# Will this change to a Trainium2 kernel pass its check?

The kernel runs 3 model parts in a row (fnetb, mingru, cerebras) on the 8 cores of one Trainium2 chip. It is written with Tile and Bass and kept as a source tree under src/, which a build step joins into one file. The check builds it, runs it in the instruction-level simulator with the race detector on, and compares the outputs with a reference. The source before the change passes.

## The change

~~~diff
--- a/src/common/exchange.py
+++ b/src/common/exchange.py
@@ -67,6 +67,9 @@
             for tick in await_:
                 G.wait_ge(tick.sem, 8)
         return self.arms(send, landed if await_ else None)
+    def swap(self, arrived, theirs, mine):
+        send = lambda arm, rank: sum(self.transfer(arm, r, arrived, theirs(rank % 2), mine(r)) for r in (rank, rank ^ 1))
+        return self.arms(send, lambda rank: self.core.POOL.wait_ge(arrived.sem, 32))
     def calm_down(self):
         self.arms(lambda arm, rank: 0, lambda rank: self.core.POOL.nop().then_inc(self.calm.sem, 1) if rank else None)
     def to_root(self, i, theirs, mine):
--- a/src/schedule.py
+++ b/src/schedule.py
@@ -25,14 +25,15 @@
         gated_part(c)
         attention(c, hand_over(c))
         dense_part(c)
-    stores = [(outs[i][256 * n : 256 * n + 256, :], part[:, :]) for i, parts in enumerate(c.parts) for n, part in enumerate(parts)]
-    for some in (stores[:1], stores[1:7], stores[7:], [(outs[2][:, :], c.third[:, :])]):
+    wide = lambda ap: ap.rearrange("(a b) d -> a (b d)", b=4)
+    stores = [(wide(outs[i][256 * n : 256 * n + 256, :]), wide(part[:, :])) for i, parts in enumerate(c.parts) for n, part in enumerate(parts)]
+    for some in (stores[:6], stores[6:], [(outs[2][:, :], c.third[:, :])]):
         store(c, some)
 def store(c, pairs):
     for arm in c.tc.SwitchCoreId([mybir.EngineType.SP], n=128):
         if arm.logical % 8 == 0:
             for out, source in pairs:
-                c.SP.dma_start(out=out, in_=source, max_dma_last_dim=1536)
+                c.SP.dma_start(out=out, in_=source)
 def send_rows(c, i):
     v = c.links.to_root(i, lambda r: c.parts[i][r // 2][128 * (r % 2) : 128 * (r % 2) + 128, :], c.mem["keep"][:])
     c.rows_sent = (c.pool, v)
@@ -85,10 +86,10 @@
     mem = c.mem
     summed = sums.receive(c, 1)
     c.stream.pump()
-    c.keys.flip("aaaa")
+    c.keys.flip("a")
     assert fnetb.EPS == mingru.EPS == consts.EPS
     kept = finish.rows(c, norm.stats(c, norm.halves(c), fnetb.EPS, True, summed, quick=True))
-    c.keys.flip("aaaa")
+    c.keys.flip("aaaaaa")
     counted = finish.mean_square(c, kept)
     c.keys.flip("a")
     warm(c, 20)
@@ -108,7 +109,7 @@
     c.stream.pump()
     c.late = Late(c.ACT, c.rank_on_act)
     prepared = trail.prepare(c, sided)
-    c.keys.flip("aaaaaa")
+    c.keys.flip("aaaaaaa")
     received = carry.receive(c)
     c.keys.flip("aaaa")
     counts = trail.trail(c, carry.combine(c, received), prepared)
@@ -144,7 +145,8 @@
     wait(c.POOL, *counted[0])
     stat = c.mem["stat"][:, 0:4]
     v = c.links.fan_out(c.links.stats, c.mem["stat_in"][:, 0:4], lambda r: of(stat, r), (c.links.rows, c.links.stats))
-    c.sliced = c.links.fan_out(c.links.slices, c.mem["x_slice"][:], lambda r: keep[:, 192 * (r % 4) : 192 * (r % 4) + 192], (c.links.slices,))
+    x_slice, row_in = c.mem["x_slice"], c.mem["row_in"]
+    c.sliced = c.links.swap(c.links.slices, lambda h: x_slice[64 * h : 64 * h + 64, :], lambda r: row_in[:, 192 * (r % 4) : 192 * (r % 4) + 192])
     c.holds(c.pool, *c.names("keep", "row_in", "x_slice", "stat", "stat_in"))
     c.holds(c.dve, keep)
     return v
@@ -173,17 +175,16 @@
     mixed = mix.cached(c, ready)
     preload(c, F.Gelu_apprx_tanh)
     mix.exchange(c, mixed)
-    c.holds(c.pool, c.parts[0][0])
 def dense_part(c):
     output.exchange(c, output.project(c))
-    c.holds(c.pool, *c.parts[0][1:], *c.parts[1][:3])
+    c.holds(c.pool, *c.parts[0], *c.parts[1][:2])
     c.links.calm_down()
     c.stream.pump()
     warm(c, 90)
     ready = widen.flip(c, widen.normalize(c))
     warm(c, 20)
     dense.up(c, ready)
-    c.holds(c.pool, c.parts[1][3])
+    c.holds(c.pool, *c.parts[1][2:])
     warm(c, 24)
     last.finish(c, dense.down(c), c.third)
 
~~~

## Review

The diff adds a method swap to src/common/exchange.py next to fan_out and calm_down, built on transfer and arms with a wait for 32 on arrived.sem. What do transfer, arms and fan_out do with queues, counts and receivers, and how many increments does each core get from them?

~~~text
$ cat -n src/common/exchange.py | sed -n '1,80p'
1	from concourse.libnrt import PhysicalAddress
2	from concourse.replica_groups import get_dma_mask_from_physical, logical_to_physical_core_id
3	from src.common.tick import Tick, wait
4	ARMS = 128
5	def route(arm, rank):
6	    there = PhysicalAddress.from_phys(logical_to_physical_core_id(arm.logical - arm.logical % 8 + rank))
7	    return dict(pid=there.pnc, routing_id=there.rid, dma_engine_mask=get_dma_mask_from_physical(arm.pa.phys, there.phys))
8	def engines(to):
9	    return bin(to["dma_engine_mask"]).count("1")
10	def share_out(arm, rank):
11	    to, narrow = route(arm, rank), min(route(arm, r)["dma_engine_mask"] for r in range(8))
12	    if to["dma_engine_mask"] != narrow:
13	        to["dma_engine_mask"] &= ~narrow
14	    assert engines(to) == 8, to
15	    return to
16	class Links:
17	    def __init__(self, core):
18	        tick = lambda name: Tick(core.tc, name, fresh=True)
19	        self.core = core
20	        self.sent, self.lent, self.cast, self.read = (tick(n) for n in ("sent", "lent", "cast", "read"))
21	        self.pair, self.shared = ([tick(f"{n}{e}") for e in range(4)] for n in ("pair", "shared"))
22	        self.ends, self.mix, self.x = (tick(n) for n in ("ends_in", "mix_in", "x_in"))
23	        self.hidden = [tick(f"hidden_in{n}") for n in range(4)]
24	        self.rows, self.stats, self.slices = (tick(n) for n in ("rows_in", "stats_in", "slices_in"))
25	        self.calm = tick("calm")
26	        self.hello = tick("hello")
27	        self.root = [tick(f"root{i}") for i in range(3)]
28	        self.reads = dict.fromkeys(range(8), 0)
29	        self.waited = dict.fromkeys(range(8), 0)
30	    def to_pair(self, arrived, read, theirs, mine):
31	        c = self.core
32	        for arm in c.POOL.switch_core_id(n=ARMS):
33	            c.POOL.remote_dma(theirs, mine, arrived.sem, read.sem, **route(arm, arm.logical % 8 ^ 1))
34	        arrived.arrives(16)
35	        read.arrives(16)
36	        return c.pool.by(c.POOL.nop())
37	    def gather(self, arrived, theirs, mine, settle=True, pattern="R p f -> S p R f"):
38	        c, G = self.core, self.core.POOL
39	        G.remote_dma_broadcast_einops(theirs, mine, arrived.sem, self.cast.sem, repeat=pattern)
40	        self.cast.arrives(G.remote_dma_broadcast_local_sem_inc)
41	        arrived.arrives(16)
42	        if settle:
43	            wait(G, *self.cast.now)
44	        c.pool.by(G.nop())
45	    def arms(self, send, landed=None):
46	        c, after = self.core, dict(self.reads)
47	        for arm in c.POOL.switch_core_id(n=ARMS):
48	            rank = arm.logical % 8
49	            after[rank] = self.reads[rank] + send(arm, rank)
50	            if landed:
51	                if after[rank] > self.waited[rank]:
52	                    c.POOL.wait_ge(self.read.sem, after[rank])
53	                landed(rank)
54	        self.reads = after
55	        if landed:
56	            self.waited = dict(after)
57	        return c.pool.by(c.POOL.nop())
58	    def transfer(self, arm, rank, arrived, theirs, mine, by=route):
59	        to = by(arm, rank)
60	        self.core.POOL.remote_dma(theirs, mine, arrived.sem, self.read.sem, **to)
61	        return engines(to)
62	    def fan_out(self, arrived, theirs, mine, await_=()):
63	        G, transfer = self.core.POOL, self.transfer
64	        def send(arm, rank):
65	            return sum(transfer(arm, r, arrived, theirs, mine(r), share_out) for r in range(8)) if rank == 0 else 0
66	        def landed(rank):
67	            for tick in await_:
68	                G.wait_ge(tick.sem, 8)
69	        return self.arms(send, landed if await_ else None)
70	    def calm_down(self):
71	        self.arms(lambda arm, rank: 0, lambda rank: self.core.POOL.nop().then_inc(self.calm.sem, 1) if rank else None)
72	    def to_root(self, i, theirs, mine):
73	        G, arrived = self.core.POOL, self.root[i]
74	        send = lambda arm, rank: self.transfer(arm, 0, arrived, theirs(rank), mine)
75	        return self.arms(send, lambda rank: G.wait_ge(arrived.sem, 96) if rank == 0 else None)
76	    def greet(self, after):
77	        c, t = self.core, self.core.mem["hello"]
78	        v = c.dve.by(c.DVE.memset(t[:, 0:8], 0.0))
79	        wait(c.POOL, c.dve, v)
80	        wait(c.POOL, *after)
~~~

Those lines show that transfer returns the engine count of the route, that fan_out has 8 per receiver from rank 0, and that arms waits first for the read count, then runs landed. What do the hunk lines in src/schedule.py store, and what do they send from keep?

~~~text
$ cat -n src/schedule.py | sed -n '1,80p'
1	from concourse import mybir
2	from src import plan
3	from src.cerebras import config as cerebras, dense, finish as last, heads, intake, mix, out as output, prepare, scores, weights, widen
4	from src.cerebras.keys import BANKS, Keys
5	from src.common import consts, norm, sums
6	from src.common.arena import BF
7	from src.common.core import Core
8	from src.common.flip import flip
9	from src.common.held import Late, Places
10	from src.common.ready import preload, spare, warm
11	from src.common.tick import wait, waits
12	from src.fnetb import angles, columns, config as fnetb, down, finish, tables, tokens, up
13	from src.mingru import carry, config as mingru, gates, out, scan, sides, trail, up as gated
14	F = mybir.ActivationFunctionType
15	def run(tc, ins, outs):
16	    c = Core(tc, ins, outs)
17	    plan.place(c)
18	    plan.stream(c)
19	    c.turned, c.keys, c.pairs, c.scanned = [], Keys(c), 0, [0, 0]
20	    c.parts = [[c.nc.dram_tensor(f"gather{i}{n}", [256, 768], BF) for n in range(4)] for i in (0, 1)]
21	    c.third = c.nc.dram_tensor("gather2", [128, 1536], BF)
22	    with c.section("all layers"):
23	        fnet_layer(c)
24	        gates_part(c)
25	        gated_part(c)
26	        attention(c, hand_over(c))
27	        dense_part(c)
28	    stores = [(outs[i][256 * n : 256 * n + 256, :], part[:, :]) for i, parts in enumerate(c.parts) for n, part in enumerate(parts)]
29	    for some in (stores[:1], stores[1:7], stores[7:], [(outs[2][:, :], c.third[:, :])]):
30	        store(c, some)
31	def store(c, pairs):
32	    for arm in c.tc.SwitchCoreId([mybir.EngineType.SP], n=128):
33	        if arm.logical % 8 == 0:
34	            for out, source in pairs:
35	                c.SP.dma_start(out=out, in_=source, max_dma_last_dim=1536)
36	def send_rows(c, i):
37	    v = c.links.to_root(i, lambda r: c.parts[i][r // 2][128 * (r % 2) : 128 * (r % 2) + 128, :], c.mem["keep"][:])
38	    c.rows_sent = (c.pool, v)
39	    c.holds(c.pool, c.mem["keep"], *c.parts[i])
40	def fnet_layer(c):
41	    consts.load(c)
42	    tables.load(c)
43	    c.stream.pump()
44	    consts.build(c)
45	    c.places = Places(c.DVE, c.DVE.partition_id())
46	    warm(c, 36)
47	    c.links.greet(c.table[1].now)
48	    spare(c)
49	    angles.turn(c, 0)
50	    angles.turn(c, 1)
51	    for k in range(8):
52	        if k + 2 < 8:
53	            angles.turn(c, k + 2)
54	        tokens.add(c, k)
55	    ready = tokens.evacuate(c)
56	    sums.send(c, 0, columns.product(c, 1, ready))
57	    columns.product(c, 0, ready)
58	    c.columns.build(0)
59	    preload(c, F.Sqrt)
60	    summed = sums.receive(c, 0)
61	    c.stream.pump()
62	    xt = c.mem["xt0"]
63	    ready = turn_over(c, 0, summed, fnetb.EPS, True, xt, fnetb.GAIN, fnetb.BIAS, idle=10, function=F.Gelu_apprx_tanh)
64	    hid = up.up(c, xt, ready, lambda: (tables.spread_rows(c), prepare.build(c)))
65	    c.stream.pump()
66	    sums.send(c, 1, down.product(c, 1, xt, hid[1]))
67	    preload(c, F.Sqrt)
68	    c.columns.build(1)
69	    gates.biases(c)
70	    down.product(c, 0, xt, hid[0])
71	def turn_over(c, e, ready, eps, centred, xt, gain, bias=None, keep=None, idle=0, function=None):
72	    pieces = norm.halves(c)
73	    assert eps == consts.EPS
74	    counted = norm.stats(c, pieces, eps, centred, ready, keep, quick=True)
75	    warm(c, idle)
76	    if centred:
77	        d, a = norm.scale(c, pieces, centred, counted)
78	        flipped = flip(c, xt, [(c.dve, d), (c.act, a)], c.mem["rows"], c.mem["ident"], gain, bias)
79	    else:
80	        flipped = flip(c, xt, [(c.dve, norm.diagonal(c, counted)), (c.act, c.kept)], keep, c.mem["diag"], gain)
~~~

The same hunks of src/schedule.py continue below line 80, with the flips, the changed send of the slices and the moved holds. Which tiles are read and written there, which core writes keep and row_in, and which engine waits stand before the send?

~~~text
$ cat -n src/schedule.py | sed -n '81,160p'
81	    preload(c, function)
82	    warm(c, 12)
83	    return sums.share(c, e, xt, flipped)
84	def gates_part(c):
85	    mem = c.mem
86	    summed = sums.receive(c, 1)
87	    c.stream.pump()
88	    c.keys.flip("aaaa")
89	    assert fnetb.EPS == mingru.EPS == consts.EPS
90	    kept = finish.rows(c, norm.stats(c, norm.halves(c), fnetb.EPS, True, summed, quick=True))
91	    c.keys.flip("aaaa")
92	    counted = finish.mean_square(c, kept)
93	    c.keys.flip("a")
94	    warm(c, 20)
95	    flipped = flip(c, mem["xt1"], [(c.dve, norm.diagonal(c, counted))], mem["keep"], mem["diag"], mingru.GAIN)
96	    c.keys.flip("dd")
97	    ready = sums.share(c, 1, mem["xt1"], flipped)
98	    send_rows(c, 0)
99	    c.holds(c.dve, mem["keep"])
100	    c.holds(c.act, mem["keep"])
101	    preload(c, F.Sigmoid)
102	    gates.forget_and_feed(c, mem["xt1"], 0, ready[0])
103	    begun = sides.begin(c, mem["xt1"])
104	    gates.forget_and_feed(c, mem["xt1"], 1, ready[1])
105	    joined = carry.join(c, scan.ends(c))
106	    sided = sides.end(c, mem["xt1"], begun)
107	    carry.exchange(c, joined)
108	    c.stream.pump()
109	    c.late = Late(c.ACT, c.rank_on_act)
110	    prepared = trail.prepare(c, sided)
111	    c.keys.flip("aaaaaa")
112	    received = carry.receive(c)
113	    c.keys.flip("aaaa")
114	    counts = trail.trail(c, carry.combine(c, received), prepared)
115	    c.stream.pump()
116	    product = lambda s: out.product(c, s, "go", 6, lambda f: (c.dve, counts[s, f]), "out_bias")
117	    sums.send(c, 2, product(1))
118	    preload(c, F.Sqrt)
119	    product(0)
120	def gated_part(c):
121	    mem = c.mem
122	    c.keys.flip("adadadada")
123	    summed = sums.receive(c, 2)
124	    c.stream.pump()
125	    wait(c.ACT, *c.rows_sent)
126	    ready = turn_over(c, 2, summed, mingru.EPS, False, mem["xt0"], mingru.MLP_GAIN, keep=mem["keep"], idle=16, function=F.Silu)
127	    counts = gated.up(c, mem["xt0"], ready)
128	    c.stream.pump()
129	    product = lambda s: out.product(c, s, "md", 8, lambda f: (c.dve, counts[f // 2, s]))
130	    sums.send(c, 3, product(1))
131	    product(0)
132	    c.keys.flip("adadad")
133	def hand_over(c):
134	    summed = sums.receive(c, 3)
135	    a, d = sums.copy(c, 0, c.mem["keep"], [n for _, n in summed])
136	    wait(c.POOL, *c.links.cast.now)
137	    wait(c.POOL, c.act, a)
138	    wait(c.POOL, c.dve, d)
139	    keep = c.mem["keep"]
140	    c.stream.pump()
141	    of = lambda t, r: t[64 * (r % 2) : 64 * (r % 2) + 64]
142	    c.links.fan_out(c.links.rows, c.mem["row_in"][:], lambda r: of(keep[:], r))
143	    counted = norm.stats(c, [keep[:, 0:384], keep[:, 384:768]], cerebras.EPS, True, [(c.act, a), (c.dve, d)])
144	    wait(c.POOL, *counted[0])
145	    stat = c.mem["stat"][:, 0:4]
146	    v = c.links.fan_out(c.links.stats, c.mem["stat_in"][:, 0:4], lambda r: of(stat, r), (c.links.rows, c.links.stats))
147	    c.sliced = c.links.fan_out(c.links.slices, c.mem["x_slice"][:], lambda r: keep[:, 192 * (r % 4) : 192 * (r % 4) + 192], (c.links.slices,))
148	    c.holds(c.pool, *c.names("keep", "row_in", "x_slice", "stat", "stat_in"))
149	    c.holds(c.dve, keep)
150	    return v
151	def attention(c, arrived):
152	    mem = c.mem
153	    send_rows(c, 1)
154	    c.stream.pump()
155	    c.keys.flip("aaaaaaadadad")
156	    assert c.keys.n == BANKS
157	    c.stream.pump()
158	    normalized = intake.normalize(c, arrived)
159	    warm(c, 24)
160	    ready = intake.flip(c, normalized)
~~~

Both blocks show row_in rows come from rank 0's keep, 64 by rank parity, and a stats send that waits for rows and stats before the swap. Open hazards: row_in overwritten during the swap, x_slice still occupied at the peer, the count of 32, parts held too briefly. What does intake.normalize, called at line 158 of src/schedule.py, do with row_in?

~~~text
$ cat -n src/cerebras/intake.py | sed -n '1,50p'
1	from src.common import norm
2	from src.common.flip import gained
3	from src.common.tick import wait
4	from src.cerebras.config import BIAS, GAIN
5	def normalize(core, arrived):
6	    c, x = core, core.mem["row_in"]
7	    for eng in (c.DVE, c.ACT):
8	        wait(eng, c.pool, arrived)
9	    counts = norm.scale(c, [x[:, 0:512], x[:, 512:768]], True, [(c.pool, arrived)] * 2, of="_in")
10	    c.holds(c.dve, x)
11	    c.holds(c.act, x)
12	    return counts
13	def flip(core, counts):
14	    c, mem = core, core.mem
15	    wait(c.PE, c.dve, counts[0])
16	    wait(c.PE, c.act, counts[1])
17	    flipped = []
18	    for h in (0, 1):
19	        for i in range(3):
20	            at = 128 * (3 * h + i)
21	            ins = c.PE.matmul(c.bank[h][:, 64 * i : 64 * i + 64], lhsT=mem["rows_in"][:, at : at + 128], rhs=mem["ident"][0:64, 0:64], start=True, stop=True)
22	        flipped.append(c.pe.by(ins))
23	    for h, eng, tick in ((0, c.DVE, c.dve), (1, c.ACT, c.act)):
24	        wait(eng, c.pe, flipped[h])
25	        for i in range(3):
26	            for j in (3 * h + i, 6 + 3 * h + i):
27	                ins = gained(c, h, mem["h_t"][:, j, :], c.bank[h][:, 64 * i : 64 * i + 64], c.columns.col(GAIN, j), c.columns.col(BIAS, j))
28	        tick.by(ins)
29	        c.holds(tick, mem["h_t"], c.bank[h], mem["cols"])
30	    c.holds(c.pe, *c.names("rows_in", "ident"), c.bank[0], c.bank[1])
31	    return [c.dve.now, c.act.now]
~~~

The lines of src/schedule.py leave open where the tiles and semaphores of the diff lie. Which lines of src place, read or write row_in, x_slice and parts, define holds, use c.sliced or links.slices, and define the bank count for the flips?

~~~text
$ grep -rnE 'row_in|x_slice|c\.sliced|links\.slices|\.parts|def holds|BANKS|stat_in|calm|def names' src
src/schedule.py:4:from src.cerebras.keys import BANKS, Keys
src/schedule.py:20:    c.parts = [[c.nc.dram_tensor(f"gather{i}{n}", [256, 768], BF) for n in range(4)] for i in (0, 1)]
src/schedule.py:28:    stores = [(outs[i][256 * n : 256 * n + 256, :], part[:, :]) for i, parts in enumerate(c.parts) for n, part in enumerate(parts)]
src/schedule.py:37:    v = c.links.to_root(i, lambda r: c.parts[i][r // 2][128 * (r % 2) : 128 * (r % 2) + 128, :], c.mem["keep"][:])
src/schedule.py:39:    c.holds(c.pool, c.mem["keep"], *c.parts[i])
src/schedule.py:142:    c.links.fan_out(c.links.rows, c.mem["row_in"][:], lambda r: of(keep[:], r))
src/schedule.py:146:    v = c.links.fan_out(c.links.stats, c.mem["stat_in"][:, 0:4], lambda r: of(stat, r), (c.links.rows, c.links.stats))
src/schedule.py:147:    c.sliced = c.links.fan_out(c.links.slices, c.mem["x_slice"][:], lambda r: keep[:, 192 * (r % 4) : 192 * (r % 4) + 192], (c.links.slices,))
src/schedule.py:148:    c.holds(c.pool, *c.names("keep", "row_in", "x_slice", "stat", "stat_in"))
src/schedule.py:156:    assert c.keys.n == BANKS
src/schedule.py:176:    c.holds(c.pool, c.parts[0][0])
src/schedule.py:179:    c.holds(c.pool, *c.parts[0][1:], *c.parts[1][:3])
src/schedule.py:180:    c.links.calm_down()
src/schedule.py:186:    c.holds(c.pool, c.parts[1][3])
src/common/core.py:29:    def holds(self, tick, *tensors):
src/common/core.py:32:    def names(self, *names):
src/common/exchange.py:25:        self.calm = tick("calm")
src/common/exchange.py:70:    def calm_down(self):
src/common/exchange.py:71:        self.arms(lambda arm, rank: 0, lambda rank: self.core.POOL.nop().then_inc(self.calm.sem, 1) if rank else None)
src/common/exchange.py:85:                c.POOL.nop().then_inc(self.calm.sem, 1)
src/common/exchange.py:87:        c.marks["calm"] = (self.calm, self.calm.arrives(1))
src/plan.py:28:    rows += [*keys(10, 16), *later(8, 13), *heads, *later(13, 16), *dense[:-4], ("calm",), *dense[-4:]]
src/cerebras/intake.py:6:    c, x = core, core.mem["row_in"]
src/cerebras/plan.py:6:    "row_in": ("act", 16896, (64, 768), BF), "rows_in": ("act", 23040, (64, 768), BF), "stat_in": ("act", 39584, (64, 8), F32),
src/cerebras/plan.py:13:    "x_slice": ("act", 30752, (128, 192), BF), "peak": ("act", 31136, (64, 16), F32), "y_own": ("act", 31200, (128, 192), BF),
src/cerebras/scores.py:3:from src.cerebras.keys import BANKS
src/cerebras/scores.py:7:    assert keys.n == BANKS
src/cerebras/out.py:7:    wait(c.PE, c.pool, c.sliced)
src/cerebras/out.py:8:    c.PE.matmul(out, lhsT=mem["ident"][:], rhs=mem["x_slice"][:], start=True, stop=False)
src/cerebras/out.py:18:    c.holds(c.pe, *c.names("ident", "x_slice", "ones", "o_bias", "all_mix"), c.bank[0])
src/cerebras/keys.py:3:BANKS = 48
~~~

The transfer in src/common/exchange.py counts engines from get_dma_mask_from_physical, imported at its line 2, and the swap waits for 32. Where in the libraries is that mask defined, so that the engine count for the own core and for the pair core can be read?

~~~text
$ grep -rnE 'def (get_dma_mask_from_physical|logical_to_physical_core_id|remote_dma|from_phys)\b' lib/concourse
(library or docs, not printed)
~~~

The greps showed the mask at lib/concourse/libnrt.py:702, holds at src/common/core.py:29 and BANKS, 48, at src/cerebras/keys.py:3; normalize waits for c.pool at the value the stats fan_out returned and passes row_in to norm.scale. New hazard: fewer flips precede the pump at line 108 of src/schedule.py. Which key tiles, banks and waits does one flip use?

~~~text
$ cat -n src/cerebras/keys.py | sed -n '1,60p'
1	from src.common import ring
2	from src.common.tick import wait
3	BANKS = 48
4	class Keys:
5	    def __init__(self, core):
6	        self.core, self.n = core, 0
7	    def flip(self, engines):
8	        c = self.core
9	        out = c.mem["flipped_keys"][:]
10	        for letter in engines:
11	            i, part = divmod(self.n, 3)
12	            w, at = c.stream.use(f"key{i}"), 4 + self.n % 4
13	            bank = ring.take(c, at)
14	            for s in range(4):
15	                to = bank[:].rearrange("p (f s n) -> p s f n", f=4, s=4)[:, s]
16	                ins = c.PE.matmul(to, lhsT=w[:, part, 128 * s : 128 * s + 128], rhs=c.mem["ident"][:].rearrange("p (f n) -> p f n", f=4), start=True, stop=True)
17	            v = c.pe.by(ins)
18	            c.holds(c.pe, bank, c.mem["ident"], c.stream.by_name[f"key{i}"].tensor)
19	            if part == 2:
20	                c.stream.free(f"key{i}")
21	            eng, tick = (c.ACT, c.act) if letter == "a" else (c.DVE, c.dve)
22	            wait(eng, c.pe, v)
23	            piece = out[:, 4 * self.n : 4 * self.n + 4, :].rearrange("p f s -> p (f s)")
24	            tick.by(eng.copy(piece, bank[:]) if letter == "a" else eng.tensor_copy(piece, bank[:]))
25	            ring.done(c, at, tick)
26	            c.holds(tick, c.mem["flipped_keys"])
27	            self.n += 1
~~~

The grep result pointed to holds at src/common/core.py:29 and names at line 32; whether stores wait for the moved parts holds stays open. How does holds record a tick, and is it consulted when a later access or store is issued, or at the release of the section?

~~~text
$ cat -n src/common/core.py | sed -n '1,75p'
1	from src.common.arena import Arena
2	from src.common.columns import Columns
3	from src.common.exchange import Links
4	from src.common.stream import Stream
5	from src.common.tick import Tick
6	class Core:
7	    def __init__(self, tc, ins, outs):
8	        self.tc, self.nc, self.ins, self.outs = tc, tc.nc, ins, outs
9	        nc = tc.nc
10	        self.PE, self.ACT, self.DVE, self.POOL, self.SP = nc.tensor, nc.scalar, nc.vector, nc.gpsimd, nc.sync
11	        self.pe, self.act, self.dve, self.pool = (Tick(tc, n) for n in ("pe", "act", "dve", "pool"))
12	        self.first, self.early, self.small, self.last = (Tick(tc, n) for n in ("first", "early", "small", "last"))
13	        self.table = [Tick(tc, f"table{i}") for i in range(7)]
14	        self.mem = Arena(nc)
15	        self.bank = self.mem.banks
16	        self.columns = Columns(self)
17	        self.stream = Stream(self)
18	        self.links = Links(self)
19	        self.listed = [self.pe, self.act, self.dve, self.pool, self.first, self.early, self.small, self.last]
20	        self.listed += self.table + self.stream.ticks
21	        self.together = [self.first, self.early, self.small, self.last, *self.table]
22	        self.free = {}
23	        self.marks = {}
24	        self.evacuated = [[] for _ in range(8)]
25	        self.kept = 0
26	        self.held = {}
27	    def section(self, name):
28	        return Section(self, name)
29	    def holds(self, tick, *tensors):
30	        assert tick.n > tick.base, tick.name
31	        self.held.update({(id(t), tick.name): (tick, tick.n, t) for t in tensors})
32	    def names(self, *names):
33	        return [self.mem[n] for n in names]
34	class Section:
35	    def __init__(self, core, name):
36	        self.core, self.name = core, name
37	    def __enter__(self):
38	        c = self.core
39	        for t in c.listed:
40	            t.base, t.seen = t.n, {}
41	        self.done, c.held = {}, {}
42	        self.ctx = c.tc.tile_critical(name=self.name, done=self.done)
43	        return self.ctx.__enter__()
44	    def __exit__(self, *error):
45	        c = self.core
46	        for tick, n, t in c.held.values():
47	            n = tick.n if tick in c.together else n
48	            self.done.setdefault((tick.sem, n - tick.base), []).append(t[:])
49	        for t in c.listed:
50	            if t.n > t.base:
51	                self.done.setdefault((t.sem, t.n - t.base), [])
52	        return self.ctx.__exit__(*error)
~~~

The grep in lib/ pointed to lib/concourse/libnrt.py:702 for the mask function, on which the count of 32 in swap rests. How many engines does the mask hold when source and destination are the same core, and when they are a pair?

~~~text
$ cat -n lib/concourse/libnrt.py | sed -n '695,760p'
(library or docs, not printed)
~~~

Keys showed that flip n takes bank 4 + n % 4 and frees a key every third flip; holds is applied at section exit; lines 702 to 709 did not show the mask's bit counts. With cumulative flips 1, 7, 8, 10 against 4, 8, 9, 11, which lines of src take PSUM banks, and where can a pump see fewer freed keys?

~~~text
$ grep -rnE 'ring\.take|def take|def done|\.bank\[|def pump|evacuated|(^|[^.])\bc\.free\b' src
src/common/sums.py:8:            ins = c.PE.matmul(c.bank[2 * s + h][:, 0:384], lhsT=lhsT, rhs=rhs(h), start=i == 0, stop=i == len(terms) - 1)
src/common/sums.py:10:    c.holds(c.pe, c.bank[2 * s], c.bank[2 * s + 1])
src/common/sums.py:15:    a = c.act.by(c.ACT.copy(out[:, 0:384], c.bank[2 * s][:, 0:384]))
src/common/sums.py:17:    d = c.dve.by(c.DVE.tensor_copy(out[:, 384:768], c.bank[2 * s + 1][:, 0:384]))
src/common/sums.py:18:    c.holds(c.act, out, c.bank[2 * s])
src/common/sums.py:19:    c.holds(c.dve, out, c.bank[2 * s + 1])
src/common/sums.py:34:        ins = c.PE.matmul(c.bank[h][:, 0:384], lhsT=c.mem["ident"][:], rhs=came[:, 384 * h : 384 * h + 384], start=False, stop=True, skip_group_check=True)
src/common/sums.py:36:    c.holds(c.pe, came, c.mem["ident"], c.bank[0], c.bank[1])
src/common/flip.py:16:            ins = c.PE.matmul(c.bank[h][:, 128 * i : 128 * i + 128], lhsT=rows[:, 128 * j : 128 * j + 128], rhs=by[:], start=True, stop=True)
src/common/flip.py:23:            piece, gains = c.bank[0][:].rearrange("p (j t) -> p j t", j=4), c.columns.span(gain, 0, 4)
src/common/flip.py:27:                ins = gained(c, h, xt[:, 0, j, :], c.bank[h][:, 128 * i : 128 * i + 128], c.columns.col(gain, j), c.columns.col(bias, j) if bias else None)
src/common/flip.py:29:        c.holds(tick, xt, c.bank[h], c.mem["cols"])
src/common/norm.py:7:    return [core.bank[h][:, 0:384] for h in (0, 1)]
src/common/core.py:24:        self.evacuated = [[] for _ in range(8)]
src/common/stream.py:42:    def pump(self):
src/common/stream.py:56:        if row[4] not in c.free:
src/common/stream.py:58:        self.placed += self.fly(row[3], row[1], row[2], c.free[row[4]])
src/common/columns.py:29:        bank = ring.take(c, 7)
src/common/ring.py:2:def take(core, i):
src/common/ring.py:3:    waits(core.PE, core.evacuated[i])
src/common/ring.py:4:    return core.bank[i]
src/common/ring.py:5:def done(core, i, tick):
src/common/ring.py:6:    core.evacuated[i] = [tick.now]
src/common/ring.py:7:    core.holds(tick, core.bank[i])
src/common/ready.py:3:    ident, out = core.mem["ident"][:], ring.take(core, i)[:, 0:128]
src/fnetb/down.py:9:        out, columns = c.bank[2 * s + h][:, 0:384], slice(384 * h, 384 * h + 384)
src/fnetb/down.py:19:    c.holds(c.pe, mem["hidden"], c.bank[2 * s], c.bank[2 * s + 1])
src/fnetb/tokens.py:10:        ins = c.PE.matmul(c.bank[4 + j][:], lhsT=lhsT, rhs=mem["angles"][:, k, :], start=k == 0, stop=k == 7)
src/fnetb/tokens.py:16:        bank = c.bank[4 + j]
src/fnetb/tokens.py:26:        c.evacuated[4 + j] = [tick.now]
src/fnetb/tokens.py:28:    c.holds(c.pe, *c.names("x_cols", "angles"), *c.bank[0:7])
src/fnetb/tokens.py:29:    c.free["values, first half"] = [c.pe.now]
src/fnetb/angles.py:3:    c, mem, bank = core, core.mem, core.bank[k % 4]
src/fnetb/tables.py:29:            bank, at = c.bank[2 * i + h], slice(384 * h, 384 * h + 384)
src/fnetb/tables.py:34:    c.holds(c.pe, *c.names("ones", "gain_row", "bias_row"), *c.bank[0:4])
src/fnetb/up.py:16:            bank = ring.take(c, i)
src/fnetb/up.py:28:    c.holds(c.pe, xt, *c.bank[4:8])
src/fnetb/finish.py:17:    c.holds(c.dve, st, wide, keep, gain, bias, c.bank[0], c.bank[1])
src/mingru/gates.py:21:        bank = ring.take(c, 5 + n)
src/mingru/gates.py:40:    c.holds(c.pe, xt, *c.bank[5:8])
(97 lines in all)
~~~

Ring takes wait for bank evacuation, and frees equal 3 keys at line 108 before and after; src/schedule.py calls pump at line 108 and elsewhere, but the body of pump was not shown. Holds act at section exit alone, so within the section they do not order a later tenant of row_in, at act offset 16896, 1536 bytes a row. The grep pointed to src/cerebras/plan.py:6. Which tiles share those bytes or x_slice's?

~~~text
$ cat -n src/cerebras/plan.py | sed -n '1,60p'
1	from src.common.arena import BF, F32
2	TENSORS = {
3	    "v_bias": ("const", 5440, (1, 384), BF), "o_bias": ("const", 6208, (1, 192), BF), "ones32": ("const", 6592, (128, 1), F32),
4	    "quarter": ("const", 6624, (128, 192), BF),
5	    "flipped_keys": ("keys", 0, (128, 192, 128), BF), "values": ("values", 0, (128, 48, 512), BF),
6	    "row_in": ("act", 16896, (64, 768), BF), "rows_in": ("act", 23040, (64, 768), BF), "stat_in": ("act", 39584, (64, 8), F32),
7	    "all_mix": ("act", 26112, (128, 8, 192), BF),
8	    "all_x": ("act", 18432, (128, 8, 102), F32), "x_sent": ("act", 29600, (128, 102), F32), "h_t": ("act", 3072, (128, 12, 64), BF), "q_t": ("act", 4608, (128, 192), BF),
9	    "k_t": ("act", 4992, (128, 192), BF), "qk": ("act", 5376, (128, 192), F32), "new_v": ("act", 36608, (64, 384), BF),
10	    "spread": ("act", 37376, (64, 3, 64), BF), "scores": ("act", 0, (128, 192), F32), "weights": ("act", 768, (64, 384), BF),
11	    "fourfold": ("act", 23040, (64, 3, 4, 128), BF), "weights_t": ("act", 34656, (128, 4, 192), BF), "mix_t": ("act", 36192, (128, 192), BF),
12	    "x_own": ("act", 37760, (128, 192), F32), "end_bias": ("act", 30368, (1, 192), BF),
13	    "x_slice": ("act", 30752, (128, 192), BF), "peak": ("act", 31136, (64, 16), F32), "y_own": ("act", 31200, (128, 192), BF),
14	    "wide_rows": ("act", 31584, (128, 1536), BF), "h2_t": ("act", 0, (128, 12, 128), BF), "hidden3": ("act", 3072, (128, 6, 128), BF),
15	    "all_hidden0": ("act", 6144, (128, 8, 128), BF), "all_hidden1": ("act", 8192, (128, 8, 256), BF),
16	    "all_hidden2": ("act", 12288, (128, 8, 256), BF), "all_hidden3": ("act", 16384, (128, 8, 128), BF),
17	}
18	def by_fours(source):
19	    return source.rearrange("b h s e -> (b h s e)").rearrange("(q p x) -> p q x", p=128, x=512)
20	def keys(ins, first, last):
21	    source = by_fours(ins["cerebras_k_past"])
22	    return [(f"key{i}", source[:, 3 * i : 3 * i + 3, :], (128, 3, 512), 2) for i in range(first, last)]
23	def values(ins, tensor, first, last, key):
24	    source = by_fours(ins["cerebras_v_past"])
25	    return [(f"value{i}", source[:, 3 * i : 3 * i + 3, :], tensor, tensor[:, 3 * i : 3 * i + 3, :], key) for i in range(first, last)]
26	def heads(ins):
27	    fours = lambda name: ins[name].rearrange("(k c p) d -> k p c d", p=128, c=4)
28	    return [(f"c{n}{k}", fours(f"cerebras_w_{n}")[k], (128, 4, 384), 2) for n in "qkv" for k in range(3)]
29	def dense(ins):
30	    up = ins["cerebras_w_up"].rearrange("(k c p) d -> k p c d", p=128, c=2)
31	    down = ins["cerebras_w_down"].rearrange("(k c p) d -> k p c d", p=128, c=8)
32	    rows = [("co", ins["cerebras_w_o"].rearrange("(c p) d -> p c d", p=128), (128, 12, 192), 3)]
33	    return rows + [(f"cu{k}", up[k], (128, 2, 768), 2) for k in range(6)] + [(f"cd{k}", down[k], (128, 8, 192), 2) for k in range(6)]
~~~

The plan lines show one tile on row_in's bytes, all_hidden3, at 16384 to 18432, and none of its act tiles overlapping x_slice at 30752 to 31136. Two questions remain, from lib/concourse/libnrt.py:702 and the dropped argument in store: what decides the mask from se_id, and what is the default of max_dma_last_dim?

~~~text
$ grep -rnE 'max_dma_last_dim: |\bse_id\b|def _dma_mask_for|0xFF00\b' lib/concourse
(library or docs, not printed)
~~~

The last grep showed that the mask is looked up from rid and se_id alone, that bits 0xFF00 occur in lib/concourse/libnrt.py:530, and that a default for max_dma_last_dim exists without its value. The bit count for the own core and that limit stay open. Does the changed kernel pass the build, the race detector and the comparison?

## Verdict

1. The change replaces rank 0's slice fan-out by sends of row_in column quarters from each core to itself and its pair, shifts key flips and holds, and reshapes and regroups the stores.
2. row_in arrival: the stats fan_out (schedule.py:146) waits on POOL for 8 rows and 8 stats counts (exchange.py:66-68), before swap's reads. Rows 64*(rank%2) and columns 192*(r%4) reproduce the old slice.
3. x_slice at the peer: the swap follows rank 0's stats send, which also preceded the old slice send. out.py:7 waits for c.sliced, taken after the new wait.
4. Overwriting row_in: normalize passes it to norm.scale, and intake.py:21 reads rows_in instead, so its output is likely there. POOL waits for read completion (exchange.py:52). In cerebras/plan.py all_hidden3 shares its bytes; its write likely comes after later POOL exchanges. This was not read.
5. Count 32: to_pair has 16 for the pair; 96 in to_root fits 4*16+4*8. The own-core mask of 16 is likely, but was not read; this weighs most.
6. Flips: 1, 7, 8, 10, 17 against 4, 8, 9, 11, 17; keys freed at line 108 stay 10//3 = 11//3 = 3. Ring waits guard the banks that ring users take.
7. Stores: holds act at section exit (core.py:46-48); send_rows already holds each part. The default of max_dma_last_dim stays open.
The risks likely come out harmless.

Forecast: passes.

## The check

~~~text
tile_stack_fnetb_mingru_cerebras.py: 51 modules, 1720 lines
Relative error of output 0 in the simulator: 3.647e-03
Relative error of output 1 in the simulator: 6.455e-03
Relative error of output 2 in the simulator: 7.509e-03
1 passed
~~~

## What the pass rests on

The check passed with relative errors from 3.647e-03 to 7.509e-03, but it did not show why. The grep named src/cerebras/out.py:7-8 as wait and reader of x_slice. Is there another wait in that file between the slice arrival and the matmul that reads x_slice?

~~~text
$ cat -n src/cerebras/out.py | sed -n '1,50p'
1	from src.common.arena import BF
2	from src.common.ready import warm
3	from src.common.tick import wait
4	def project(core):
5	    c, mem, out = core, core.mem, core.bank[0][:, 0:192]
6	    w = c.stream.use("co")
7	    wait(c.PE, c.pool, c.sliced)
8	    c.PE.matmul(out, lhsT=mem["ident"][:], rhs=mem["x_slice"][:], start=True, stop=False)
9	    c.PE.matmul(out, lhsT=mem["ones"][:], rhs=mem["o_bias"][:], start=False, stop=False)
10	    warm(c, 30)
11	    wait(c.PE, *c.links.mix.now)
12	    for head in range(12):
13	        g, i = divmod(head, 3)
14	        lhsT = mem["all_mix"][:, 2 * g : 2 * g + 2, :].rearrange("p r (b h) -> p h (r b)", h=3)[:, i]
15	        ins = c.PE.matmul(out, lhsT=lhsT, rhs=w[:, head, :], start=False, stop=head == 11)
16	    v = c.pe.by(ins)
17	    c.stream.free("co")
18	    c.holds(c.pe, *c.names("ident", "x_slice", "ones", "o_bias", "all_mix"), c.bank[0])
19	    return v
20	def exchange(core, summed):
21	    c, mem, x = core, core.mem, core.mem["x_sent"]
22	    out = c.bank[0][:, 0:192]
23	    wait(c.DVE, c.pe, summed)
24	    c.DVE.tensor_copy(x[:, 0:96].bitcast(BF), out)
25	    v = c.dve.by(c.DVE.bn_stats(x[:, 96:102], out))
26	    c.dve.by(c.DVE.tensor_copy(mem["x_own"][:], out))
27	    wait(c.POOL, c.dve, v)
28	    c.links.gather(c.links.x, mem["all_x"][:], x[:])
29	    c.holds(c.dve, x, mem["x_own"], c.bank[0])
30	    c.holds(c.pool, x, mem["all_x"])
~~~

Between the slice wait at out.py:7 and the matmul at line 8 no other wait stands; the mix wait comes at line 11. The order thus rests on the count of 32 that POOL meets before it takes c.sliced. What does the check report when that count is halved?

The count of 32 on slices_in makes POOL wait for both halves of x_slice, the own core's and the pair core's, before it takes the tick c.sliced that PE waits for at out.py:7. With 16, likely met by 16 increments from either sender or by a mixture of both, neither half is guaranteed: the matmul at out.py:8 may read x_slice while a half is still in flight.

~~~diff
--- a/src/common/exchange.py
+++ b/src/common/exchange.py
@@ -69,7 +69,7 @@
         return self.arms(send, landed if await_ else None)
     def swap(self, arrived, theirs, mine):
         send = lambda arm, rank: sum(self.transfer(arm, r, arrived, theirs(rank % 2), mine(r)) for r in (rank, rank ^ 1))
-        return self.arms(send, lambda rank: self.core.POOL.wait_ge(arrived.sem, 32))
+        return self.arms(send, lambda rank: self.core.POOL.wait_ge(arrived.sem, 16))
     def calm_down(self):
         self.arms(lambda arm, rank: 0, lambda rank: self.core.POOL.nop().then_inc(self.calm.sem, 1) if rank else None)
     def to_root(self, i, theirs, mine):
~~~

The build should accept the kernel; the simulator's race detector likely stops the run with a SemaphoreRace on slices_in, since increments from two cores can meet the wait for 16, or otherwise with a RaceCondition on x_slice.

~~~text
tile_stack_fnetb_mingru_cerebras.py: 51 modules, 1720 lines
E   concourse.bass_interp.WorkerRaceCondition: Worker process crashed during simulation: 1 (exit code 1), 2 (exit code 1), 4 (exit code 1), 5 (exit code 1), 6 (exit code 1), 8 (exit code 1)
E   Worker 2 raised bass_rust.SemaphoreRace: Pool (I-5958) waits for semaphore $143 slices_in >= 16, which can be met by core 0 (I-5950) (incremented it to 16) and also by core 1 (I-5954) (incremented it to 32): on hardware the wait may pass after either.
E   (The other workers' errors are in this exception's `raised`, and on stderr.)
1 failed
~~~

## Why

In src/common/exchange.py, swap fills each x_slice in two halves, one sent by the core itself and one by its pair. POOL waits for slices_in to reach 32 before c.sliced is taken, and src/cerebras/out.py:7 makes PE wait for that tick ahead of the matmul that reads x_slice. The kernel passed with 32. With that count alone set to 16, worker 2 (core 1) raised SemaphoreRace: the wait could be met by core 0, which brought slices_in to 16, and also by core 1, which brought it to 32. The runs do not isolate the wait for row_in, the moved flips and holds, or the regrouped stores. The slices wait held at the sum of the increments from all transfers into that core's x_slice, 8 before and 32 after, and failed at half of the 32.

Read before the verdict: src/common/exchange.py:1-80, src/schedule.py:1-80, src/schedule.py:81-160, src/cerebras/intake.py:1-50, src/cerebras/keys.py:1-60, src/common/core.py:1-75, lib/concourse/libnrt.py:695-760, src/cerebras/plan.py:1-60.
